# Will this change to a Trainium2 kernel pass its check?

The kernel runs 3 model parts in a row (mamba780, stable3, mt5d) on the 8 cores of one Trainium2 chip. It is written with Tile and Bass and kept as a source tree under src/, which a build step joins into one file. The check builds it, runs it in the instruction-level simulator with the race detector on, and compares the outputs with a reference. The source before the change passes.

## The change

~~~diff
--- a/src/common/exchange.py
+++ b/src/common/exchange.py
@@ -1,7 +1,7 @@
 ALL = [list(range(8))]
-def gather(kit, every, mine, pattern):
-    with kit.tc.collective(replica_groups=ALL, shared_outs=[every], sems=1) as link:
-        came = link.sems[0]
-        due = link.remote_dma_broadcast_einops(every, mine, remote_sem=came, repeat=pattern)
-        link.wait_inc(came, due.remote_sem_inc() if hasattr(due, "remote_sem_inc") else due, acquire=[every])
+def gather(kit, *sends):
+    with kit.tc.collective(replica_groups=ALL, shared_outs=[every for every, _, _ in sends], sems=len(sends)) as link:
+        due = [link.remote_dma_broadcast_einops(every, mine, remote_sem=came, repeat=how) for came, (every, mine, how) in zip(link.sems, sends)]
+        for came, inc, (every, _, _) in zip(link.sems, due, sends):
+            link.wait_inc(came, inc, acquire=[every])
 
--- a/src/mamba780/intake.py
+++ b/src/mamba780/intake.py
@@ -10,17 +10,17 @@
     m["x"] = kit.stream.fetch("m.x", [128, D], ins["mamba780_x"][:, :], BF16)
     m["w_z"] = kit.stream.fetch("m.w_z", [128, KD, MINE], rows("w_z"), BF16)
     m["w_pg"] = kit.stream.fetch("m.w_pg", [128, KD, 256], rows("w_u")[:, :, 3072:], BF16)
+    m["g_a"] = small(kit, "g_a", KD, 0, BF16)
+    nc.scalar.dma_start(out=m["g_a"][:], in_=ins["mamba780_g_a"][:].rearrange("(p k) -> p k", k=KD))
+    m["w_dt"] = kit.sbuf("m.w_dt", [128, KD, H], BF16)
+    nc.scalar.dma_start(out=m["w_dt"][:], in_=rows("w_dt"))
+    m["row"] = kit.sbuf("m.row", [1, 2 * H], BF16)
+    for i, name in enumerate(("dt_bias", "a_log")):
+        nc.scalar.dma_start(out=m["row"][:, H * i : H * i + H], in_=ins["mamba780_" + name][:].rearrange("(one h) -> one h", one=1))
     act_pid = nc.scalar.partition_id()
     m["taps_rows"] = kit.sbuf("m.taps", [TAPS, 640], BF16)
     nc.scalar.dma_start(out=m["taps_rows"][:, :MINE], in_=ins["mamba780_taps"][:, ds(act_pid * MINE, MINE)])
     nc.scalar.dma_start(out=m["taps_rows"][:, MINE:], in_=ins["mamba780_taps"][:, 3072:])
-    m["w_dt"] = kit.sbuf("m.w_dt", [128, KD, H], BF16)
-    nc.scalar.dma_start(out=m["w_dt"][:], in_=rows("w_dt"))
-    m["g_a"] = small(kit, "g_a", KD, 0, BF16)
-    nc.scalar.dma_start(out=m["g_a"][:], in_=ins["mamba780_g_a"][:].rearrange("(p k) -> p k", k=KD))
-    m["row"] = kit.sbuf("m.row", [1, 2 * H], BF16)
-    for i, name in enumerate(("dt_bias", "a_log")):
-        nc.scalar.dma_start(out=m["row"][:, H * i : H * i + H], in_=ins["mamba780_" + name][:].rearrange("(one h) -> one h", one=1))
     m["skip"] = kit.sbuf("m.skip", [2, 3], BF16)
     nc.scalar.dma_start(out=m["skip"][:], in_=ins["mamba780_skip"][:].rearrange("(i two) -> two i", two=2))
     m["g_rows"] = kit.sbuf("m.g_rows", [3, 128], BF16)
@@ -48,8 +48,10 @@
     for i in (3, 4, 0, 1, 2):
         for j in range(TAPS):
             tap = columns[:, TAPS * i + j : TAPS * i + j + 1]
-            engine = nc.vector if i >= 3 else nc.gpsimd
-            engine.tensor_scalar(out=m["taps"][:, i, j, :], in0=ident[:], scalar1=tap, scalar2=None, op0=ALU.mult)
+            if i >= 3:
+                nc.vector.tensor_scalar(out=m["taps"][:, i, j, :], in0=ident[:], scalar1=tap, scalar2=None, op0=ALU.mult)
+            else:
+                nc.scalar.activation(out=m["taps"][:, i, j, :], in_=ident[:], func=ACT.Copy, scale=tap)
     m["u"] = kit.sbuf("m.u", [128, 5, TAPS - 1 + 128], BF16)
     nc.vector.memset(m["u"][:, :, : TAPS - 1], 0.0)
 def scalars(kit, m):
--- a/src/mamba780/out.py
+++ b/src/mamba780/out.py
@@ -19,9 +19,9 @@
     return step
 def gather_mix(kit, m):
     m["all"] = kit.sbuf("m.all", [128, 8, 386], BF16)
-    gather(kit, m["all"][:], m["pay"][:], "R p c -> S p R c")
+    gather(kit, (m["all"][:], m["pay"][:], "R p c -> S p R c"))
 def gather_y(kit, m, y0):
-    gather(kit, y0.rearrange("p (r c) -> p r c", r=8), m["y"][:], "R p c -> S p R c")
+    gather(kit, (y0.rearrange("p (r c) -> p r c", r=8), m["y"][:], "R p c -> S p R c"))
 def store(kit, y0):
     kit.nc.sync.dma_start(out=kit.outs[0][:, :], in_=y0)
 
--- a/src/mamba780/plan.py
+++ b/src/mamba780/plan.py
@@ -1,24 +1,25 @@
 from src.common.plan import ACTS, KT0, KT1, V2
+_B = KT1 + 9216
 SBUF = {
     "m.w_pg": (KT0, 6144),
     "m.w_val": (KT0 + 6144, 9216),
     "m.w_z": (KT0 + 15360, 9216),
-    "m.x": (KT1, 3072),
-    "m.xn": (KT1 + 3072, 3072),
-    "m.hT": (KT1 + 6144, 3072),
-    "m.tanh": (KT1 + 9216, 1536),
-    "m.tanh2": (KT1 + 10752, 1536),
-    "m.u2": (KT1 + 12288, 1280),
-    "m.gate2": (KT1 + 13568, 1536),
-    "m.vdt": (KT1 + 15104, 768),
-    "m.w_dt": (KT1 + 15872, 160),
-    "m.taps": (KT1 + 16032, 1280),
-    "m.u": (KT1 + 17312, 1312),
-    "m.diags": (KT1 + 18624, 5120),
-    "m.skips": (KT1 + 23744, 768),
-    "m.g_rows": (KT1 + 24512, 256),
-    "m.row": (KT1 + 24768, 32),
-    "m.skip": (KT1 + 24800, 32),
+    "m.diags": (KT0 + 24576, 5120),
+    "m.tanh": (KT0 + 29696, 1536),
+    "m.tanh2": (KT0 + 31232, 1536),
+    "m.u2": (KT1, 1280),
+    "m.gate2": (KT1 + 1280, 1536),
+    "m.vdt": (KT1 + 2816, 768),
+    "m.w_dt": (KT1 + 3584, 160),
+    "m.taps": (KT1 + 3744, 1280),
+    "m.u": (KT1 + 5024, 1312),
+    "m.skips": (KT1 + 6336, 768),
+    "m.g_rows": (KT1 + 7104, 256),
+    "m.row": (KT1 + 7360, 32),
+    "m.skip": (KT1 + 7392, 32),
+    "m.x": (_B, 3072),
+    "m.xn": (_B + 3072, 3072),
+    "m.hT": (_B + 6144, 3072),
     "m.w_o": (V2, 9216),
     "m.fade": (V2 + 9216, 3072),
     "m.link": (V2 + 12288, 1536),
--- a/src/mt5d/config.py
+++ b/src/mt5d/config.py
@@ -3,10 +3,11 @@
 H = HEADS // PAIRS
 MINE = H * E
 HID = FFN // CORES
+OUT = D // CORES
 KD = D // 128
 RT = SRC // 128
 EPS = 1e-6
 SCALE = 0.125
 FOUR, EIGHT = ("core_a", "core_b"), ("core_a", "core_b", "hbm")
-SHARDS = {f"mt5d_w_{n}": (None, FOUR) for n in ("q", "k", "v", "cq", "ck", "cv")} | {f"mt5d_w_{n}": (None, EIGHT) for n in ("gate", "up")}
+SHARDS = {f"mt5d_w_{n}": (None, FOUR) for n in ("q", "k", "v", "cq", "ck", "cv")} | {f"mt5d_w_{n}": (None, EIGHT) for n in ("gate", "up", "down")}
 
--- a/src/mt5d/ffn.py
+++ b/src/mt5d/ffn.py
@@ -2,13 +2,14 @@
 from src.common.matmul import over_k
 from src.common.pointwise import gelu2
 from src.common.types import ALU, BF16, F32
-from src.mt5d.config import HID, KD, D, T
+from src.mt5d.config import HID, KD, OUT, D, T
 from src.mt5d.stream import HALF, halves
-def hidden(kit, d):
-    nc = kit.nc
-    ps = kit.bank(1, "d_gu", [128, 4, T])
+def project(kit, d):
+    ps = d["gu"] = kit.bank(1, "d_gu", [128, 4, T])
     for i in range(4):
         over_k(kit, ps[:, i, :], [d["w_gu"][:, k, 128 * i : 128 * i + 128] for k in range(KD)], [d["hT"][:, k, :] for k in range(KD)])
+def hidden(kit, d):
+    nc, ps = kit.nc, d["gu"]
     g0, g1, g2, g3 = (kit.sbuf(f"d.g{i}", [128, 2, T], F32) for i in range(4))
     roots = d["R"][:].unsqueeze(1).to_broadcast([128, 2, T])
     nc.vector.tensor_tensor(out=g0[:], in0=ps[:, :2, :], in1=roots, op=ALU.mult)
@@ -18,13 +19,20 @@
     nc.vector.scalar_tensor_tensor(out=d["hid"][:], in0=g3[:], scalar=0.5, in1=g1[:], op0=ALU.mult, op1=ALU.mult)
 def send_hidden(kit, d):
     d["every"] = kit.sbuf("d.all", [128, 8, 2 * T], BF16)
-    gather(kit, d["every"][:], d["hid"][:].rearrange("p i t -> p (i t)"), "R p c -> S p R c")
+    gather(kit, (d["every"][:], d["hid"][:].rearrange("p i t -> p (i t)"), "R p c -> S p R c"))
+def down(kit, d):
+    every = d["every"]
+    ps = kit.bank(1, "d_down", [T, OUT])
+    over_k(kit, ps[:], [every[:, k // 2, T * (k % 2) : T * (k % 2) + T] for k in range(16)], [d["w_down"][:, k, :] for k in range(16)])
+    mine = kit.sbuf("d.down", [T, OUT], BF16)
+    kit.nc.vector.tensor_copy(mine[:], ps[:])
+    d["downs"] = kit.sbuf("d.downs", [T, 8, OUT], BF16)
+    gather(kit, (d["downs"][:], mine[:], "R p c -> S p R c"))
 def finish(kit, d):
-    nc, every = kit.nc, d["every"]
-    y = kit.sbuf("d.y", [T, D], BF16)
+    nc = kit.nc
+    y, downs = kit.sbuf("d.y", [T, D], BF16), d["downs"][:].rearrange("p r c -> p (r c)")
     for half, out in enumerate(halves(d)):
         cols = slice(HALF * half, HALF * half + HALF)
-        over_k(kit, out, [every[:, k // 2, T * (k % 2) : T * (k % 2) + T] for k in range(16)], [d["w_down"][k // 8][:, k % 8, cols] for k in range(16)], first=False)
-        (nc.scalar.copy if half else nc.vector.tensor_copy)(y[:, cols], out)
+        nc.vector.tensor_tensor(out=y[:, cols], in0=out, in1=downs[:, cols], op=ALU.add)
         nc.sync.dma_start(out=kit.outs[2][:, cols], in_=y[:, cols])
 
--- a/src/mt5d/loads.py
+++ b/src/mt5d/loads.py
@@ -1,6 +1,6 @@
 from src.common.matmul import transposes
 from src.common.types import BF16
-from src.mt5d.config import HID, KD, MINE, PAIRS, RT, D
+from src.mt5d.config import HID, KD, MINE, OUT, PAIRS, RT, D
 GAINS = ("g_a", "g_c", "g_m")
 def gains(kit, d):
     d["gain_rows"] = kit.sbuf("d.gain_rows", [3, D], BF16)
@@ -28,7 +28,7 @@
     w = kit.sbuf("d.w_gu", [128, KD, 2 * HID], BF16)
     rows = [kit.ins["mt5d_w_" + name][:, :].rearrange("(p k) n -> p k n", k=KD) for name in ("gate", "up")]
     d["w_gu"] = kit.stream.load(w, *((w[:, :, HID * i : HID * i + HID], rows[i]) for i in range(2)))
-def down(kit, d, half):
-    w = kit.ins["mt5d_w_down"][:, :].rearrange("(k p) n -> p k n", p=128)[:, 8 * half : 8 * half + 8, :]
-    d["w_down"][half] = kit.stream.fetch(f"d.w_down{half}", [128, 8, D], w, BF16)
+def down(kit, d):
+    w = kit.ins["mt5d_w_down"][:, :].rearrange("(k p) n -> p k n", p=128)
+    d["w_down"] = kit.stream.fetch("d.w_down", [128, 16, OUT], w, BF16)
 
--- a/src/mt5d/plan.py
+++ b/src/mt5d/plan.py
@@ -14,8 +14,9 @@
     "d.w_co": (KT2 + 12288, 12288),
     "d.kmT": (KT2 + 24576, 3840),
     "d.vm": (KT2 + 28416, 1920),
-    "d.w_down0": (V0, 12288),
-    "d.w_down1": (V0 + 12288, 12288),
+    "d.w_down": (V0, 3072),
+    "d.down": (V0 + 3072, 192),
+    "d.downs": (V0 + 3264, 1536),
         "d.xn": (WIN + 3072, 1536),
     "d.hT": (WIN + 4608, 1152),
     "d.qT": (WIN + 5760, 576),
--- a/src/mt5d/stream.py
+++ b/src/mt5d/stream.py
@@ -20,7 +20,7 @@
     for k0, k1 in ((0, 3), (3, KD)):
         scale = d[gain][:, k0:k1].unsqueeze(2).to_broadcast([128, k1 - k0, T])
         nc.vector.tensor_tensor(out=d["hT"][:, k0:k1, :], in0=flat[:, k0:k1, :T], in1=scale, op=ALU.mult)
-def roots(kit, d, parts, spread=True):
+def roots(kit, d, parts):
     nc = kit.nc
     ms, rs = small(kit, "ms", 2, 96)[:T, :], small(kit, "rs", 1, 128)[:T, :]
     junk = kit.sbuf("d.junk", [T, HALF], BF16)
@@ -29,11 +29,11 @@
     nc.gpsimd.tensor_scalar(out=rs, in0=ms[:, 0:1], scalar1=ms[:, 1:2], scalar2=EPS, op0=ALU.add, op1=ALU.add)
     nc.gpsimd.tensor_tensor(out=rs, in0=rs, in1=kit.consts.minus_half[:T, :], op=ALU.pow)
     d["rs"] = rs
-    if spread:
-        ps = kit.bank(5, "d_roots", [128, T])
-        d["R"] = kit.sbuf("d.R", [128, T], F32)
-        nc.tensor.matmul(ps[:], lhsT=rs.to_broadcast([T, 128]), rhs=kit.consts.ident32[:T, :T], start=True, stop=True)
-        nc.scalar.copy(d["R"][:], ps[:])
+def roots_row(kit, d):
+    ps = kit.bank(5, "d_roots", [128, T])
+    d["R"] = kit.sbuf("d.R", [128, T], F32)
+    kit.nc.tensor.matmul(ps[:], lhsT=d["rs"].to_broadcast([T, 128]), rhs=kit.consts.ident32[:T, :T], start=True, stop=True)
+    kit.nc.scalar.copy(d["R"][:], ps[:])
 def copied(kit, d):
     x = kit.sbuf("d.xn", [T, D], BF16)
     for i, part in enumerate(halves(d)):
@@ -59,9 +59,9 @@
     kit.nc.gpsimd.memset(d["mixT"][64:, 1, :], 0.0)
     kit.nc.vector.tensor_copy(d["mixT"][:, 0, :], out[:, 0, :])
     kit.nc.scalar.copy(d["mixT"][:64, 1, :], out[:64, 1, :])
-def send_heads(kit, d, place):
+def send_heads(kit, d, place, *more):
     d["every"] = kit.sbuf(place, [128, 8, 2 * T], BF16)
-    gather(kit, d["every"][:], d["mixT"][:].rearrange("p s t -> p (s t)"), "R p c -> S p R c")
+    gather(kit, (d["every"][:], d["mixT"][:].rearrange("p s t -> p (s t)"), "R p c -> S p R c"), *more)
 def add_heads(kit, d, w):
     every = d["every"]
     left = [every[:, 2 * i, :T] for i in range(PAIRS)] + [every[:64, 2 * i, T:] for i in range(PAIRS)]
--- a/src/schedule.py
+++ b/src/schedule.py
@@ -1,4 +1,5 @@
 from src.common.consts import late_consts
+from src.common.exchange import gather
 from src.common.matmul import warm_bank
 from src.common.types import BF16, ORDERED
 from src.mamba780 import decay, intake, mix, out, project
@@ -8,55 +9,62 @@
 def start(kit, m, s):
     m.update(intake.load(kit))
     intake.load_out(kit, m)
-    loads.pieces(kit, s, "k", 0, 8)
-    for name in "qkv":
-        loads.projection(kit, s, name)
+    loads.pieces(kit, s, "k", 0, 4)
 def mamba780(kit, m, s, d, y0):
+    qkv.window(kit, s, 0)
     warm_bank(kit, 2, 12)
     intake.normed(kit, m)
+    qkv.window(kit, s, 1)
     intake.steps_row(kit, m)
     intake.taps(kit, m)
     loads.vectors(kit, s)
     mt5d_loads.gains(kit, d)
+    warm_bank(kit, 6, 4)
     project.steps(kit, m)
     decay.steps(kit, m)
+    project.channels(kit, m, project.LINKS, 2)
     project.gates(kit, m)
-    project.channels(kit, m, project.LINKS, 2)
+    project.tapped(kit, m, project.LINKS, 2)
     decay.decays(kit, m)
+    project.gated(kit, m)
+    decay.fades(kit, m)
     project.channels(kit, m, project.VALUES, 3)
-    project.tapped(kit, m, project.LINKS, 2)
-    decay.fades(kit, m)
-    project.gated(kit, m)
     intake.scalars(kit, m)
     decay.links(kit, m)
     project.tapped(kit, m, project.VALUES, 3)
     decay.values(kit, m)
     mix.mixed(kit, m)
     out.gather_mix(kit, m)
+    qkv.window(kit, s, 2)
     late_consts(kit)
-    keys.units(kit, s, 0, 16, banks=WIDE)
-    out.output(kit, m)
+    keys.units(kit, s, 0, 10, banks=WIDE)
+    step = out.output(kit, m)
+    kit.stream.hold(step)
+    loads.pieces(kit, s, "k", 4, 8)
+    for name in "qkv":
+        loads.projection(kit, s, name)
     out.gather_y(kit, m, y0)
     norm.scalars(kit, s)
     mt5d_loads.gain_columns(kit, d)
-    keys.units(kit, s, 16, 32, banks=WIDE)
+    keys.units(kit, s, 10, 24, banks=WIDE)
 def stable3(kit, s, d, y0):
     norm.normed(kit, s, y0)
-    qkv.windows(kit, s)
     loads.pieces(kit, s, "k", 8, 12)
-    loads.pieces(kit, s, "v", 0, 4)
     norm.residual(kit, s, y0)
     qkv.project(kit, s, "q")
     qkv.turned(kit, s, "q")
+    keys.units(kit, s, 24, 28, "s")
     qkv.project(kit, s, "k")
     qkv.queries(kit, s)
     qkv.turned(kit, s, "k")
+    keys.units(kit, s, 28, 32, "s")
     qkv.project(kit, s, "v")
     qkv.fresh(kit, s)
+    loads.pieces(kit, s, "v", 0, 8)
     attention(kit, s, d, y0)
-    warm_bank(kit, 4, 12)
+    warm_bank(kit, 4, 14)
     step = stable_out.output(kit, s, 0)
-    stable_out.gather_y(kit, s, 0)
+    gather(kit, stable_out.send_y(kit, s, 0))
     kit.stream.hold(step)
     mt5d_loads.heads(kit, d, "q", "k", "v")
     stable_out.output(kit, s, 1)
@@ -64,7 +72,6 @@
     for name in ("S", "G", "P", "pn", "dg"):
         s[name] = {}
     s["mixT"] = kit.sbuf("s.mixT", [80, 4, 96], BF16)
-    loads.pieces(kit, s, "v", 4, 8)
     scores.scores(kit, s, 0)
     keys.units(kit, s, 32, 36, banks=(0, 1, 6, 7))
     scores.softmax(kit, s, 0)
@@ -91,29 +98,27 @@
     mt5d_loads.outward(kit, d, "o")
     mt5d_loads.memory(kit, d)
     mt5d_loads.heads(kit, d, "ck", "cv")
-    stream.begin(kit, d, y1)
     stream.roots(kit, d, [y1[:, :384], y1[:, 384:]])
     warm_bank(kit, 4, 2)
     selfattn.project(kit, d)
-    warm_bank(kit, 5, 2)
+    stream.roots_row(kit, d)
+    stream.begin(kit, d, y1)
     selfattn.scores(kit, d)
     warm_bank(kit, 1, 12)
     selfattn.softmax(kit, d)
     selfattn.mixed(kit, d)
-    stream.send_heads(kit, d, "d.all")
+    stream.send_heads(kit, d, "d.all", stable_out.send_y(kit, s, 1))
     memory.transposed(kit, d)
     memory.keys(kit, d, 0)
-    memory.keys(kit, d, 1)
     step = stream.add_heads(kit, d, d["w_o"])
     kit.stream.hold(step)
     mt5d_loads.heads(kit, d, "cq")
     mt5d_loads.outward(kit, d, "co")
     mt5d_loads.hidden(kit, d)
-    mt5d_loads.down(kit, d, 0)
-    stable_out.gather_y(kit, s, 1)
-    warm_bank(kit, 2, 3)
+    mt5d_loads.down(kit, d)
+    memory.keys(kit, d, 1)
     stream.turned(kit, d, stream.copied(kit, d), "g_c")
-    stream.roots(kit, d, stream.halves(d), spread=False)
+    stream.roots(kit, d, stream.halves(d))
     for r in range(2):
         memory.values(kit, d, r)
     cross.queries(kit, d)
@@ -121,22 +126,23 @@
         memory.values(kit, d, r)
     cross.attend(kit, d)
     stream.send_heads(kit, d, "d.all2")
-    warm_bank(kit, 2, 18)
-    step = stream.add_heads(kit, d, d["w_co"])
-    kit.stream.hold(step)
-    mt5d_loads.down(kit, d, 1)
+    warm_bank(kit, 2, 14)
+    stream.add_heads(kit, d, d["w_co"])
     stable_out.store(kit, s, 0)
     stable_out.store(kit, s, 1)
     warm_bank(kit, 2, 4)
     stream.turned(kit, d, stream.copied(kit, d), "g_m")
     stream.roots(kit, d, stream.halves(d))
     warm_bank(kit, 3, 2)
+    ffn.project(kit, d)
+    stream.roots_row(kit, d)
     ffn.hidden(kit, d)
     ffn.send_hidden(kit, d)
-    warm_bank(kit, 2, 28)
+    warm_bank(kit, 2, 24)
+    ffn.down(kit, d)
     ffn.finish(kit, d)
 def run(kit):
-    m, s, d = {}, {"raw_k": {}, "raw_v": {}, "kT": {}, "ps": {}}, {"w_down": {}}
+    m, s, d = {}, {"raw_k": {}, "raw_v": {}, "kT": {}, "ps": {}, "win": {}}, {"w_down": {}}
     with kit.tc.manual_schedule(engines=ORDERED):
         start(kit, m, s)
         y0 = kit.sbuf("s.y0", [128, 2560], BF16)
--- a/src/stable3/out.py
+++ b/src/stable3/out.py
@@ -4,7 +4,7 @@
 from src.stable3.config import NEXT, REST, B, E, H
 def gather_mix(kit, s):
     s["all"] = kit.sbuf("s.all", [E, 8, H, B], BF16)
-    gather(kit, s["all"][:].rearrange("e r h b -> e r (h b)"), s["mixT"][:].rearrange("e h b -> e (h b)"), "R p c -> S p R c")
+    gather(kit, (s["all"][:].rearrange("e r h b -> e r (h b)"), s["mixT"][:].rearrange("e h b -> e (h b)"), "R p c -> S p R c"))
 def output(kit, s, part):
     w, width, at = ((s["w_next"], NEXT, 0), (s["w_rest"], REST, NEXT))[part]
     every = s["all"]
@@ -13,10 +13,9 @@
     y = s[f"y{part}"] = kit.sbuf(f"s.y{part}_", [B, width], BF16)
     kit.nc.vector.tensor_tensor(out=y[:], in0=ps[:], in1=s["res"][:, at : at + width], op=ALU.add)
     return last
-def gather_y(kit, s, part):
-    width = (NEXT, REST)[part]
-    s[f"every{part}"] = kit.sbuf(f"s.every{part}", [B, 8, width], BF16)
-    gather(kit, s[f"every{part}"][:], s[f"y{part}"][:], "R p c -> S p R c")
+def send_y(kit, s, part):
+    s[f"every{part}"] = kit.sbuf(f"s.every{part}", [B, 8, (NEXT, REST)[part]], BF16)
+    return s[f"every{part}"][:], s[f"y{part}"][:], "R p c -> S p R c"
 def store(kit, s, part):
     lo, width = ((0, NEXT), (8 * NEXT, REST))[part]
     kit.nc.sync.dma_start(out=kit.outs[1][:, lo : lo + 8 * width], in_=s[f"every{part}"][:].rearrange("p r c -> p (r c)"))
--- a/src/stable3/plan.py
+++ b/src/stable3/plan.py
@@ -9,7 +9,7 @@
     "s.w_k": (KT2 + 12800, 12800),
     "s.xn": (KT2 + 25600, 3072),
     "s.hT": (KT2 + 28672, 3840),
-    **{f"s.k{i}": (WIN + PIECE * i, PIECE) for i in range(4)},
+    **{f"s.k{i}": (KT1 + 12288 + PIECE * i, PIECE) for i in range(4)},
     **{f"s.k{4 + i}": (V0 + PIECE * i, PIECE) for i in range(4)},
     **{f"s.k{8 + i}": (V2 + PIECE * i, PIECE) for i in range(4)},
     "s.w_v": (V1, 12800),
--- a/src/stable3/qkv.py
+++ b/src/stable3/qkv.py
@@ -1,10 +1,9 @@
 from src.common.matmul import over_k, transposes
 from src.common.types import ALU, BF16, F32
 from src.stable3.config import BLOCKS, KD, MINE, PER, TURN, B, E, H
-def windows(kit, s):
-    s["win"] = [kit.sbuf(f"s.win{i}", [128, 129, 32], BF16) for i in range(BLOCKS)]
-    for win in s["win"]:
-        kit.nc.gpsimd.memset(win[:], 0.0)
+def window(kit, s, i):
+    s["win"][i] = kit.sbuf(f"s.win{i}", [128, 129, 32], BF16)
+    kit.nc.vector.memset(s["win"][i][:], 0.0)
 def project(kit, s, name):
     ps = s["ps"][name] = kit.bank(2 + "qkv".index(name), f"{name}_ps", [B, H, E])
     over_k(kit, ps[:].rearrange("b h e -> b (h e)"), [s["hT"][:, k, :] for k in range(KD)], [s["w_" + name][:, k, :] for k in range(KD)])
~~~

## Review

The change moves SBUF plans, reorders loads, joins gathers and shards w_down. Which base addresses do KT0, KT1, KT2, V0, V1, V2, WIN and ACTS stand for?

~~~text
$ grep -rnE . src/common/plan.py
1:CONST, KT0, KT1, KT2 = 0, 4096, 36864, 69632
2:WIN, V0, V1, V2, ACTS, END = 102400, 127168, 147648, 168128, 188608, 212800
3:SBUF = {
4:    "ident": (0, 256),
5:    "ident32": (256, 512),
6:    "upper": (768, 512),
7:    "late": (1280, 512),
8:    "causal": (1792, 384),
9:    "mask4": (2176, 32),
10:    "ones": (2208, 32),
11:    "minus_half": (2240, 32),
12:    "mask16": (2272, 64),
13:    "fours": (2336, 64),
14:    "ones_row": (2400, 256),
15:    "halves": (2656, 256),
16:}
~~~

The bases are KT0 4096, KT1 36864, KT2 69632, WIN 102400. The new m.xn sits at 49152, where s.k0 is now put too. Which other tiles does src/stable3/plan.py place there?

~~~text
$ cat -n src/stable3/plan.py | sed -n '1,41p'
1	from src.common.plan import ACTS, CONST, KT0, KT1, KT2, V0, V1, V2, WIN
2	PIECE = 5120
3	_A = ACTS + 6880
4	SBUF = {
5	    "s.kT0": (KT0, 32768),
6	    "s.kT1": (KT1, 32768),
7	    "s.kT2": (KT2, 32768),
8	    "s.w_q": (KT2, 12800),
9	    "s.w_k": (KT2 + 12800, 12800),
10	    "s.xn": (KT2 + 25600, 3072),
11	    "s.hT": (KT2 + 28672, 3840),
12	    **{f"s.k{i}": (WIN + PIECE * i, PIECE) for i in range(4)},
13	    **{f"s.k{4 + i}": (V0 + PIECE * i, PIECE) for i in range(4)},
14	    **{f"s.k{8 + i}": (V2 + PIECE * i, PIECE) for i in range(4)},
15	    "s.w_v": (V1, 12800),
16	    **{f"s.win{i}": (WIN + 8256 * i, 8256) for i in range(3)},
17	    **{f"s.v{4 * i + q}": (at + PIECE * q, PIECE) for i, at in enumerate((V0, V1, V2)) for q in range(4)},
18	    "s.w_next": (KT0, 6144),
19	    "s.w_rest": (KT0 + 6144, 14336),
20	    "s.all": (ACTS, 6144),
21	    "s.y0": (_A, 5120),
22	    "s.every1": (_A, 3584),
23	    "s.q": (_A + 5120, 640),
24	    "s.k": (_A + 5760, 640),
25	    "s.v": (_A + 6400, 640),
26	    "s.knT": (_A + 7040, 768),
27	    "s.vn": (_A + 7808, 480),
28	    "s.turn": (_A + 8288, 768),
29	    "s.raw": (_A + 9056, 512),
30	    "s.p": (_A + 9568, 1024),
31	    **{f"s.diag{i}": (CONST + 2912 + 256 * i, 256) for i in range(3)},
32	    "s.o": (_A + 10848, 160),
33	    "s.mixT": (_A + 11008, 768),
34	    "s.res": (_A + 11776, 640),
35	    "s.y0_": (_A + 12416, 192),
36	    "s.y1_": (_A + 12608, 448),
37	    "s.every0": (_A + 13056, 1536),
38	    "s.rows": (_A + 14592, 1024),
39	    "s.turn_row": (_A + 15616, 64),
40	    "s.small": (_A + 15680, 768),
41	}
~~~

The plan has s.k0 at WIN before the change; afterwards s.k0 starts at KT1+12288, equal to the new start of m.xn at 46080+3072, and s.k1 starts at 54272, inside m.hT (52224 to 55296). When are these tiles allocated and last used in the schedule?

~~~text
$ cat -n src/schedule.py | sed -n '1,80p'
1	from src.common.consts import late_consts
2	from src.common.matmul import warm_bank
3	from src.common.types import BF16, ORDERED
4	from src.mamba780 import decay, intake, mix, out, project
5	from src.mt5d import cross, ffn, loads as mt5d_loads, memory, selfattn, stream
6	from src.stable3 import keys, loads, norm, out as stable_out, qkv, scores, values
7	WIDE = (4, 5, 6, 7)
8	def start(kit, m, s):
9	    m.update(intake.load(kit))
10	    intake.load_out(kit, m)
11	    loads.pieces(kit, s, "k", 0, 8)
12	    for name in "qkv":
13	        loads.projection(kit, s, name)
14	def mamba780(kit, m, s, d, y0):
15	    warm_bank(kit, 2, 12)
16	    intake.normed(kit, m)
17	    intake.steps_row(kit, m)
18	    intake.taps(kit, m)
19	    loads.vectors(kit, s)
20	    mt5d_loads.gains(kit, d)
21	    project.steps(kit, m)
22	    decay.steps(kit, m)
23	    project.gates(kit, m)
24	    project.channels(kit, m, project.LINKS, 2)
25	    decay.decays(kit, m)
26	    project.channels(kit, m, project.VALUES, 3)
27	    project.tapped(kit, m, project.LINKS, 2)
28	    decay.fades(kit, m)
29	    project.gated(kit, m)
30	    intake.scalars(kit, m)
31	    decay.links(kit, m)
32	    project.tapped(kit, m, project.VALUES, 3)
33	    decay.values(kit, m)
34	    mix.mixed(kit, m)
35	    out.gather_mix(kit, m)
36	    late_consts(kit)
37	    keys.units(kit, s, 0, 16, banks=WIDE)
38	    out.output(kit, m)
39	    out.gather_y(kit, m, y0)
40	    norm.scalars(kit, s)
41	    mt5d_loads.gain_columns(kit, d)
42	    keys.units(kit, s, 16, 32, banks=WIDE)
43	def stable3(kit, s, d, y0):
44	    norm.normed(kit, s, y0)
45	    qkv.windows(kit, s)
46	    loads.pieces(kit, s, "k", 8, 12)
47	    loads.pieces(kit, s, "v", 0, 4)
48	    norm.residual(kit, s, y0)
49	    qkv.project(kit, s, "q")
50	    qkv.turned(kit, s, "q")
51	    qkv.project(kit, s, "k")
52	    qkv.queries(kit, s)
53	    qkv.turned(kit, s, "k")
54	    qkv.project(kit, s, "v")
55	    qkv.fresh(kit, s)
56	    attention(kit, s, d, y0)
57	    warm_bank(kit, 4, 12)
58	    step = stable_out.output(kit, s, 0)
59	    stable_out.gather_y(kit, s, 0)
60	    kit.stream.hold(step)
61	    mt5d_loads.heads(kit, d, "q", "k", "v")
62	    stable_out.output(kit, s, 1)
63	def attention(kit, s, d, y0):
64	    for name in ("S", "G", "P", "pn", "dg"):
65	        s[name] = {}
66	    s["mixT"] = kit.sbuf("s.mixT", [80, 4, 96], BF16)
67	    loads.pieces(kit, s, "v", 4, 8)
68	    scores.scores(kit, s, 0)
69	    keys.units(kit, s, 32, 36, banks=(0, 1, 6, 7))
70	    scores.softmax(kit, s, 0)
71	    scores.scores(kit, s, 1)
72	    keys.units(kit, s, 36, 42, banks=(0, 1, 6, 7))
73	    values.spread(kit, s, 0)
74	    scores.softmax(kit, s, 1)
75	    keys.units(kit, s, 42, 48, banks=(0, 1, 6, 7))
76	    loads.pieces(kit, s, "v", 8, 12)
77	    loads.out_weights(kit, s)
78	    out.store(kit, y0[:, :1536])
79	    values.spread(kit, s, 1)
80	    scores.scores(kit, s, 2)
~~~

Those schedule lines are the calls before the change. Which lines of intake.py allocate m.x, m.xn and m.hT?

~~~text
$ cat -n src/mamba780/intake.py | sed -n '1,80p'
1	from src.common import norms
2	from src.common.matmul import transposes
3	from src.common.types import ACT, ALU, BF16, F32, ds
4	from src.mamba780.config import EPS, H, KD, MINE, OUT, TAPS, D
5	def small(kit, name, width, at, dtype=F32):
6	    return kit.sbuf("m.small", [128, width], dtype, part=at)
7	def load(kit):
8	    nc, ins, m = kit.nc, kit.ins, {}
9	    rows = lambda name: ins["mamba780_" + name][:, :].rearrange("(p k) n -> p k n", k=KD)
10	    m["x"] = kit.stream.fetch("m.x", [128, D], ins["mamba780_x"][:, :], BF16)
11	    m["w_z"] = kit.stream.fetch("m.w_z", [128, KD, MINE], rows("w_z"), BF16)
12	    m["w_pg"] = kit.stream.fetch("m.w_pg", [128, KD, 256], rows("w_u")[:, :, 3072:], BF16)
13	    act_pid = nc.scalar.partition_id()
14	    m["taps_rows"] = kit.sbuf("m.taps", [TAPS, 640], BF16)
15	    nc.scalar.dma_start(out=m["taps_rows"][:, :MINE], in_=ins["mamba780_taps"][:, ds(act_pid * MINE, MINE)])
16	    nc.scalar.dma_start(out=m["taps_rows"][:, MINE:], in_=ins["mamba780_taps"][:, 3072:])
17	    m["w_dt"] = kit.sbuf("m.w_dt", [128, KD, H], BF16)
18	    nc.scalar.dma_start(out=m["w_dt"][:], in_=rows("w_dt"))
19	    m["g_a"] = small(kit, "g_a", KD, 0, BF16)
20	    nc.scalar.dma_start(out=m["g_a"][:], in_=ins["mamba780_g_a"][:].rearrange("(p k) -> p k", k=KD))
21	    m["row"] = kit.sbuf("m.row", [1, 2 * H], BF16)
22	    for i, name in enumerate(("dt_bias", "a_log")):
23	        nc.scalar.dma_start(out=m["row"][:, H * i : H * i + H], in_=ins["mamba780_" + name][:].rearrange("(one h) -> one h", one=1))
24	    m["skip"] = kit.sbuf("m.skip", [2, 3], BF16)
25	    nc.scalar.dma_start(out=m["skip"][:], in_=ins["mamba780_skip"][:].rearrange("(i two) -> two i", two=2))
26	    m["g_rows"] = kit.sbuf("m.g_rows", [3, 128], BF16)
27	    nc.scalar.dma_start(out=m["g_rows"][:], in_=ins["mamba780_g_o"][:].rearrange("(i p) -> i p", p=128))
28	    pid = kit.pid = nc.sync.partition_id()
29	    m["w_val"] = kit.stream.fetch("m.w_val", [128, KD, MINE], rows("w_u")[:, :, ds(pid * MINE, MINE)], BF16)
30	    return m
31	def load_out(kit, m):
32	    m["w_o"] = kit.stream.fetch("m.w_o", [128, 24, OUT], kit.ins["mamba780_w_o"][:, :].rearrange("(k p) n -> p k n", p=128), BF16)
33	    m["xres"] = kit.stream.fetch("m.xres", [128, OUT], kit.ins["mamba780_x"][:, ds(kit.pid * OUT, OUT)], BF16)
34	def steps_row(kit, m):
35	    nc = kit.nc
36	    wide = kit.bank(5, "row_ps", [128, 2 * H])
37	    nc.tensor.matmul(wide[:], lhsT=kit.consts.ones_row[:], rhs=m["row"][:], start=True, stop=True)
38	    m["bias"], m["rate"] = small(kit, "bias", H, 32), small(kit, "rate", H, 256)
39	    nc.vector.tensor_copy(m["bias"][:], wide[:, :H])
40	    nc.scalar.activation(out=m["rate"][:], in_=wide[:, H:], func=ACT.Exp)
41	def taps(kit, m):
42	    nc, ident = kit.nc, kit.consts.ident
43	    flat = kit.bank(4, "taps_t", [128, 5, TAPS], BF16)
44	    transposes(kit, flat[:, :, :], [m["taps_rows"][:, 128 * i : 128 * i + 128] for i in range(5)], ident)
45	    columns = small(kit, "taps", 5 * TAPS, 160)
46	    nc.vector.tensor_copy(columns[:], flat[:].rearrange("p i j -> p (i j)"))
47	    m["taps"] = kit.sbuf("m.diags", [128, 5, TAPS, 128], BF16)
48	    for i in (3, 4, 0, 1, 2):
49	        for j in range(TAPS):
50	            tap = columns[:, TAPS * i + j : TAPS * i + j + 1]
51	            engine = nc.vector if i >= 3 else nc.gpsimd
52	            engine.tensor_scalar(out=m["taps"][:, i, j, :], in0=ident[:], scalar1=tap, scalar2=None, op0=ALU.mult)
53	    m["u"] = kit.sbuf("m.u", [128, 5, TAPS - 1 + 128], BF16)
54	    nc.vector.memset(m["u"][:, :, : TAPS - 1], 0.0)
55	def scalars(kit, m):
56	    nc, ident = kit.nc, kit.consts.ident
57	    flat = kit.bank(5, "gain_t", [128, 1, 4], BF16)
58	    transposes(kit, flat[:, :, :], [m["g_rows"][:, :]], ident)
59	    m["gain_o"] = small(kit, "gain_o", 3, 288)
60	    nc.vector.tensor_copy(m["gain_o"][:], flat[:, 0, :3])
61	    wide = kit.bank(4, "skip_ps", [128, 3])
62	    nc.tensor.matmul(wide[:], lhsT=kit.consts.halves[:], rhs=m["skip"][:], start=True, stop=True)
63	    skip = small(kit, "skip", 3, 96)
64	    nc.vector.tensor_copy(skip[:], wide[:])
65	    m["skips"] = kit.sbuf("m.skips", [128, 3, 128], BF16)
66	    for i in range(3):
67	        nc.vector.tensor_scalar(out=m["skips"][:, i, :], in0=ident[:], scalar1=skip[:, i : i + 1], scalar2=0.25, op0=ALU.mult, op1=ALU.mult)
68	def normed(kit, m):
69	    nc = kit.nc
70	    ms, rs = small(kit, "ms", 1, 352), small(kit, "rs", 1, 384)
71	    xn = kit.sbuf("m.xn", [128, D], BF16)
72	    norms.mean_square_dve(kit, m["x"][:], xn[:], ms[:], D)
73	    norms.inverse_root(kit, rs[:], ms[:], EPS)
74	    norms.scaled(kit, xn[:], m["x"][:], rs[:])
75	    m["hT"] = kit.sbuf("m.hT", [128, KD, 128], BF16)
76	    cols = xn[:].rearrange("t (p k) -> t k p", k=KD)
77	    for half in range(2):
78	        k0 = 6 * half
79	        flat = kit.bank(half, f"x_t{half}", [128, 6, 128], BF16)
80	        transposes(kit, flat[:, :, :], [cols[:, k0 + i, :] for i in range(6)], kit.consts.ident)
~~~

The intake lines give the owners of the m tiles. How does src/common/stream.py order its loads, and what does hold wait for?

~~~text
$ cat -n src/common/stream.py | sed -n '1,23p'
1	from src.common.order import after
2	RING = 10
3	class Stream:
4	    def __init__(self, kit):
5	        self.kit = kit
6	        self.ring = [kit.tc.alloc_semaphore(f"stream{i}") for i in range(RING)]
7	        self.started = 0
8	        self.held_by = None
9	    def hold(self, step):
10	        self.held_by = step
11	    def load(self, tile, *pieces):
12	        sem = self.ring[self.started % RING]
13	        self.started += 1
14	        with self.kit.tc.tile_critical(name=f"load{self.started}", done={(sem, 16 * len(pieces)): [tile[:]]}) as section:
15	            if self.held_by is not None:
16	                after(self.kit, section, self.held_by.ins, "the stream pauses for an exchange")
17	                self.held_by = None
18	            for out, in_ in pieces:
19	                self.kit.nc.sync.dma_start(out=out, in_=in_).then_inc(sem, 16)
20	        return tile
21	    def fetch(self, name, shape, in_, dtype):
22	        tile = self.kit.sbuf(name, shape, dtype)
23	        return self.load(tile, (tile[:], in_))
~~~

Stream.load puts each DMA on sync in a ring of 10 semaphores, and normed allocates m.xn after start has loaded s.k0. Who reads the k pieces?

~~~text
$ cat -n src/stable3/keys.py | sed -n '1,18p'
1	from src.common.matmul import transposes, warm
2	from src.common.types import BF16, F32
3	from src.stable3.config import EACH, GROUPS, STEPS, E
4	def unit(kit, s, n, engine, bank):
5	    nc = kit.nc
6	    group, half = n // 2, n % 2
7	    block = group // GROUPS
8	    if n % (2 * GROUPS) == 0:
9	        s["kT"][block] = kit.sbuf(f"s.kT{block}", [E, GROUPS, STEPS, 128], BF16)
10	    raw = s["raw_k"][group // EACH][:, group % EACH, :]
11	    flat = kit.bank(bank, f"k_t{n}", [E, 8, 128], BF16)
12	    warm(kit, flat[:, :2, :].bitcast(F32))
13	    transposes(kit, flat[:, :, :], [raw[:, E * j : E * j + E] for j in range(8 * half, 8 * half + 8)], kit.consts.ident)
14	    out = s["kT"][block][:, group % GROUPS, 8 * half : 8 * half + 8, :]
15	    (nc.vector.tensor_copy if engine == "v" else nc.scalar.copy)(out, flat[:])
16	def units(kit, s, first, last, engines="vsvsv", banks=(6, 7)):
17	    for n in range(first, last):
18	        unit(kit, s, n, engines[n % len(engines)], banks[n % len(banks)])
~~~

keys.py line 10, in unit, takes the k pieces from raw_k for the transposes; units calls unit, and schedule.py calls keys.units after normed. What do the docs say on releasing a tile, reallocating its bytes, and a later read of the old tile?

~~~text
$ grep -rnE '[Rr]eleas|deadlock|same bytes|offset=' docs
(library or docs, not printed)
~~~

Which values have EACH, GROUPS and STEPS, and so which units read each key piece?

~~~text
$ grep -rnE = src/stable3/config.py
1:B, D, HEADS, E, PAST = 96, 2560, 32, 80, 128
2:CORES = 8
3:H = HEADS // CORES
4:MINE = H * E
5:KD = D // 128
6:STEPS, CHUNKS = 16, 8
7:GROUPS, EACH = 8, 2
8:RUN = 4
9:BLOCKS, PER = 3, 32
10:EPS = 1e-6
11:SCALE = 0.111803399
12:TURN = 10
13:ROWS = 32
14:NEXT, REST = 96, 224
15:EIGHT = ("core_a", "core_b", "hbm")
16:SHARDS = {f"stable3_w_{n}": (None, EIGHT) for n in "qkv"} | {f"stable3_{n}_past": (None, EIGHT, None, None) for n in "kv"}
~~~

The grep of the docs pointed to programming-models/02-tile.md lines 48 to 65 on tile offsets. EACH is 2, so s.k0 is read by units 0 to 3. Does the first write of the later tile wait for users of the earlier tile that come later in the program?

~~~text
$ cat -n docs/trainium-docs/programming-models/02-tile.md | sed -n '44,68p'
(library or docs, not printed)
~~~

Page line 48: the first write of a tile placed by offset waits for the last use of tiles written earlier on its bytes. Line 62 names a narrower case in which the compile stops: one single instruction has its input tile and its output tile, two different tiles, on the same bytes. Which src lines set ORDERED and manual_schedule, which fix the order of the engines?

~~~text
$ grep -rnE 'ORDERED|manual_schedule|def after|SIZE =|part=' src
src/stable3/norm.py:6:    return kit.sbuf("s.small", [128, width], dtype, part=at)
src/mamba780/intake.py:6:    return kit.sbuf("m.small", [128, width], dtype, part=at)
src/schedule.py:3:from src.common.types import BF16, ORDERED
src/schedule.py:140:    with kit.tc.manual_schedule(engines=ORDERED):
src/common/kit.py:10:    def sbuf(self, name, shape, dtype, part=0):
src/common/arena.py:15:    def sbuf(self, name, shape, dtype, part=0):
src/common/order.py:3:def after(kit, later, earlier, reason):
src/common/types.py:4:SIZE = {BF16: 2, F32: 4}
src/common/types.py:9:ORDERED = {_ENGINE.PE, _ENGINE.Activation, _ENGINE.DVE, _ENGINE.SP, _ENGINE.Pool}
src/mt5d/cross.py:19:    p = d["cp"][h] = kit.sbuf("d.p", [T, SRC], BF16, part=2 * SRC * h)
src/mt5d/cross.py:28:    pT = kit.sbuf("d.pT", [128, RT, T], BF16, part=2 * RT * T * h)
src/mt5d/stream.py:7:    return kit.sbuf("d.small", [128, width], dtype, part=at)
~~~

m.xn needs the landed m.x. Does mean_square_dve write m.xn after reading m.x, so that its first write waits for that load?

~~~text
$ cat -n src/common/norms.py | sed -n '1,12p'
1	from src.common.types import ACT, ALU, AXIS, F32
2	def mean_square(kit, row, junk, out, width):
3	    kit.nc.scalar.activation(out=junk, in_=row, func=ACT.Square, scale=width**-0.5, accum_out=out)
4	def mean_square_dve(kit, row, junk, out, width):
5	    kit.nc.vector.scalar_tensor_tensor(out=junk, in0=row, scalar=1.0 / width, in1=row, op0=ALU.mult, op1=ALU.mult, accum_out=out)
6	def inverse_root(kit, out, mean, eps):
7	    kit.nc.gpsimd.tensor_scalar(out=out, in0=mean, scalar1=eps, scalar2=None, op0=ALU.add)
8	    kit.nc.gpsimd.tensor_tensor(out=out, in0=out, in1=kit.consts.minus_half[: out.shape[0], :], op=ALU.pow)
9	def scaled(kit, out, row, scale):
10	    kit.nc.vector.tensor_scalar(out=out, in0=row, scalar1=scale, scalar2=None, op0=ALU.mult)
11	def centred(kit, out, row, mean, scale):
12	    kit.nc.vector.tensor_scalar(out=out, in0=row, scalar1=mean, scalar2=scale, op0=ALU.subtract, op1=ALU.mult)
~~~

Where does the projection code have readers of hT?

~~~text
$ grep -rnE . src/mamba780/project.py
1:from src.common.matmul import over_k
2:from src.common.pointwise import silu2
3:from src.common.types import BF16, F32
4:from src.mamba780.config import KD, TAPS
5:PUT, GET = 3, 4
6:LINKS, VALUES = (PUT, GET), (0, 1, 2)
7:def steps(kit, m):
8:    m["dt_ps"] = kit.bank(5, "dt_ps", [128, 6])
9:    over_k(kit, m["dt_ps"][:], [m["hT"][:, k, :] for k in range(KD)], [m["w_dt"][:, k, :] for k in range(KD)])
10:def channels(kit, m, tiles, bank):
11:    u = kit.bank(bank, f"u_ps{bank}", [128, len(tiles), 128])
12:    for at, i in enumerate(tiles):
13:        w, lo = (m["w_pg"], 128 * at) if i >= PUT else (m["w_val"], 128 * i)
14:        over_k(kit, u[:, at, :], [w[:, k, lo : lo + 128] for k in range(KD)], [m["hT"][:, k, :] for k in range(KD)])
15:    kit.nc.scalar.copy(m["u"][:, tiles[0] : tiles[-1] + 1, TAPS - 1 :], u[:])
16:def tapped(kit, m, tiles, bank):
17:    out = kit.bank(bank, f"tap_ps{bank}", [128, len(tiles), 128])
18:    for at, i in enumerate(tiles):
19:        over_k(kit, out[:, at, :], [m["taps"][:, i, j, :] for j in range(TAPS)], [m["u"][:, i, j : j + 128] for j in range(TAPS)])
20:    if "u2" not in m:
21:        m["u2"] = kit.sbuf("m.u2", [128, 5, 128], BF16)
22:    tmp = kit.sbuf("m.tanh", [128, 3, 128], F32)[:, : len(tiles), :]
23:    silu2(kit, m["u2"][:, tiles[0] : tiles[-1] + 1, :], out[:], tmp)
24:def gates(kit, m):
25:    z = m["z_ps"] = kit.bank(0, "z_ps", [128, 3, 128])
26:    for i in range(3):
27:        over_k(kit, z[:, i, :], [m["w_z"][:, k, 128 * i : 128 * i + 128] for k in range(KD)], [m["hT"][:, k, :] for k in range(KD)])
28:def gated(kit, m):
29:    m["gate2"] = kit.sbuf("m.gate2", [128, 3, 128], F32)
30:    tmp = kit.sbuf("m.tanh2", [128, 3, 128], F32)
31:    silu2(kit, m["gate2"][:], m["z_ps"][:], tmp[:])
~~~

project.py reads m.hT in steps, gates and channels, all ahead of keys.units, and norms.py line 5 makes the first write of m.xn wait for m.x. Which tile claims the bytes first is not proved, so that stays a weighed point. Does the build find the cycle between m.xn and s.k0?

## Verdict

1. The change moves m.xn to KT1+12288 = 49152 (to 52224) and m.hT to 52224 (to 55296). It also moves s.k0 to 49152 (to 54272) and s.k1 to 54272. Before, s.k0 lay at WIN 102400, clear of both.
2. start writes s.k0 and s.k1 on sync (stream.py line 19) before mamba780 calls normed. Six stream loads stand ahead of s.k0, and it needs no other data.
3. The first write of m.xn is mean_square_dve on the vector engine (norms.py line 5), after m.x has landed. The first write of a tile placed by offset waits for the last use of tiles written earlier on its bytes.
4. With EACH = 2, s.k0 is read by units 0 to 3 and s.k1 by units 4 to 7, on the tensor engine. Those transposes are written after the transposes of m.xn and every reader of m.hT in project.py, and schedule.py line 140 keeps the written order.
5. So m.xn waits for s.k0's readers, which stand behind the transposes of m.xn: a cycle. The risk is open in one point: if m.xn claimed the bytes before s.k0, the load would merely wait. Sync likely reaches s.k0 first.
6. s.kT1 starts at unit 16, after the readers of s.k0 to s.k3 (units 0 to 15), which closes that overlap. The stream's ring counts, joined gathers, the overlap of s.every1 with s.y0, and sharded w_down were not worked through and stay open, weighed lower.

Forecast: deadlock.

## The check

~~~text
tile_stack_mamba780_stable3_mt5d.py: 37 modules, 1250 lines
E   concourse.bass_interp.DeadlockException: Deadlock detected!
E   Tile m_xn_220 (needed by I-221, InstTensorScalarPtr from src/common/norms.py:5) is waiting for a slot of tag 'offset=49152 bytes=3072 bufs=1 align_bytes=32' of pool 'arena' (bufs=1); live tiles on the bytes of that tag's free slots: s_k0_182.
E   If tiles on the same bytes must be live at the same time, give one of them other bytes, for example with offset= or a larger ring window.
Core 0 deadlocked waiting for tile slot m_xn_220 (space=SB, bytes=393216, tag=Some("offset=49152 bytes=3072 bufs=1 align_bytes=32_arena_95")) in I-221
(cores stuck: [0]; every core's waits and its program are in check.log)
1 failed
~~~

## Finding the cause

The build found the cycle: m.xn waits for the slot at 49152 that s.k0 holds. Plan lines offer V1 at 147648, with s.w_v there. Which lines of src name V1, or load into V1, in the changed tree?

~~~text
$ grep -rnE 'V1|_B|w_v"|"v", [0-9]|"qkv"' src
src/stable3/config.py:16:SHARDS = {f"stable3_w_{n}": (None, EIGHT) for n in "qkv"} | {f"stable3_{n}_past": (None, EIGHT, None, None) for n in "kv"}
src/stable3/values.py:26:        raw = s["raw_v"][(GROUPS * i + two) // EACH]
src/stable3/plan.py:1:from src.common.plan import ACTS, CONST, KT0, KT1, KT2, V0, V1, V2, WIN
src/stable3/plan.py:15:    "s.w_v": (V1, 12800),
src/stable3/plan.py:17:    **{f"s.v{4 * i + q}": (at + PIECE * q, PIECE) for i, at in enumerate((V0, V1, V2)) for q in range(4)},
src/stable3/qkv.py:8:    ps = s["ps"][name] = kit.bank(2 + "qkv".index(name), f"{name}_ps", [B, H, E])
src/mamba780/plan.py:2:_B = KT1 + 9216
src/mamba780/plan.py:20:    "m.x": (_B, 3072),
src/mamba780/plan.py:21:    "m.xn": (_B + 3072, 3072),
src/mamba780/plan.py:22:    "m.hT": (_B + 6144, 3072),
src/schedule.py:44:    for name in "qkv":
src/schedule.py:63:    loads.pieces(kit, s, "v", 0, 8)
src/schedule.py:83:    loads.pieces(kit, s, "v", 8, 12)
src/schedule.py:145:    m, s, d = {}, {"raw_k": {}, "raw_v": {}, "kT": {}, "ps": {}, "win": {}}, {"w_down": {}}
src/common/arena.py:4:SBUF_BYTES = 212_800
src/common/arena.py:11:                assert at % 32 == 0 and at + size <= SBUF_BYTES, (name, at, size)
src/common/plan.py:2:WIN, V0, V1, V2, ACTS, END = 102400, 127168, 147648, 168128, 188608, 212800
src/mt5d/selfattn.py:14:    over_k(kit, v_ps[:], right, [d["w_v"][:, k, :] for k in range(KD)])
src/mt5d/plan.py:10:    "d.w_v": (KT1 + 16896, 2304),
~~~

The grep shows that only s.w_v (V1 to V1+12800) and s.v4 to s.v7 name V1 in the plans, and schedule.py loads both after the mamba780 readers of m.x, m.xn and m.hT. Does the build order the kernel once these three tiles lie at V1?

The scheduler names m_xn_220, needed by the vector instruction of norms.py line 5, waiting for the bytes at 49152 that s_k0_182 holds. In src/mamba780/plan.py the line _B = KT1 + 9216 puts m.xn at 49152 and m.hT at 52224; the changed src/stable3/plan.py puts s.k0 at KT1 + 12288 = 49152 and s.k1 at 54272. start loads s.k0 on sync before normed writes m.xn. The last read of s.k0 is a tensor-engine transpose in keys.units(kit, s, 0, 10), written after the transposes of m.xn. Those wait for the write of m.xn, which waits for the release of s.k0, and the written order of the tensor engine closes the cycle. m.hT, which overlaps s.k0 and s.k1, would meet the same.

~~~diff
--- a/src/mamba780/plan.py
+++ b/src/mamba780/plan.py
@@ -1,5 +1,5 @@
-from src.common.plan import ACTS, KT0, KT1, V2
-_B = KT1 + 9216
+from src.common.plan import ACTS, KT0, KT1, V1, V2
+_B = V1
 SBUF = {
     "m.w_pg": (KT0, 6144),
     "m.w_val": (KT0 + 6144, 9216),
~~~

The build likely finds no cycle, since 147648 to 156864 is free until s.w_v is loaded after out.output, and s.k0 to s.k3 keep their early loads. The kernel then likely passes on all three outputs.

~~~text
tile_stack_mamba780_stable3_mt5d.py: 37 modules, 1250 lines
Relative error of output 0 in the simulator: 3.911e-03
Relative error of output 1 in the simulator: 4.921e-03
Relative error of output 2 in the simulator: 7.563e-03
1 passed
~~~

## Why

In the changed kernel src/mamba780/plan.py put m.xn at 49152, where src/stable3/plan.py put s.k0. start loads s.k0, and normed, written later, writes m.xn. The tensor-engine transposes that read s.k0 stand in keys.units, behind the transposes of m.xn, which need that write. The write waited for the bytes of s.k0, so the wait closed on itself: the build stopped with m_xn_220 waiting and s_k0_182 live. Setting _B to V1 moved m.x, m.xn and m.hT together, and that run passed. It does not isolate m.xn from m.hT, whose bytes overlapped s.k0 and s.k1.

To carry away: the build failed with m.xn on the bytes of s.k0, which was loaded before normed and read after it, and the check passed with the two on separate bytes, as in the source before the change and in the repaired version.

Read before the verdict: src/stable3/plan.py:1-41, src/schedule.py:1-80, src/mamba780/intake.py:1-80, src/common/stream.py:1-23, src/stable3/keys.py:1-18, docs/trainium-docs/programming-models/02-tile.md:44-68, src/common/norms.py:1-12.
